# Will this change to a Trainium2 kernel pass its check?

The kernel runs 3 model parts in a row (swinl, fnetl, tinyllama) on the 8 cores of one Trainium2 chip. It is written with Tile and Bass and kept as a source tree under src/, which a build step joins into one file. The check builds it, runs it in the instruction-level simulator with the race detector on, and compares the outputs with a reference. The source before the change passes.

## The change

~~~diff
--- a/src/common/stream.py
+++ b/src/common/stream.py
@@ -1,4 +1,4 @@
-RING = 4
+RING = 3
 HEAD = 10
 PIECE = 4096
 class Stream:
--- a/src/schedule.py
+++ b/src/schedule.py
@@ -65,9 +65,9 @@
     consts.small(k, fnetl_config.EPS)
     k.rank_pool = nc.gpsimd.partition_id()
 def second_loads(k):
-    k.sp.wait(k.at["s3"])
+    k.sp.wait(k.at["s2"])
     k.stream.until("w_dn1")
-    swinl_loads.block(k, k.rank_pool, k.at["s3"])
+    swinl_loads.block(k, k.rank_pool, k.at["s2"])
     fnetl_loads.channels(k, "cos_d", k.pool_side, k.rank_pool)
 def swinl(k):
     nc = k.nc
--- a/src/swinl/attention.py
+++ b/src/swinl/attention.py
@@ -99,6 +99,7 @@
     qkv.v_out(k, 0, 6, dve)
     qkv.keys_out(k, 1, 7)
     scores(k, 2)
+    loads()
     row_max(k, 2)
     exp(k, 1)
     transpose(k, 0, 0)
@@ -108,7 +109,6 @@
     qkv.q_out(k, 2, 7, act)
     exp(k, 2)
     scores(k, 3)
-    loads()
     row_max(k, 3)
     qkv.keys(k, 2, 6)
     qkv.keys_out(k, 2, 6)
~~~

## Review

The diff lowers RING from 4 to 3 in src/common/stream.py and moves a wait and a load call from s3 to s2. This look opens the whole Stream class from that hunk. What does RING size, how are slots placed and reused, and which waits guard the reuse of a slot?

~~~text
$ cat -n src/common/stream.py | sed -n '1,70p'
1	RING = 4
2	HEAD = 10
3	PIECE = 4096
4	class Stream:
5	    def __init__(self, k):
6	        self.k, self.n, self.queue, self.begun = k, 0, [], []
7	        self.ring = [k.tc.alloc_semaphore(f"load_{i}") for i in range(RING + HEAD)]
8	    def add(self, loads):
9	        for name, dst, src in loads:
10	            rows = dst.shape[1] if len(dst.shape) == 3 else 1
11	            step = rows
12	            while step > 1 and 2 * step * dst.shape[-1] > PIECE:
13	                step = -(-step // 2)
14	            for lo in range(0, rows, step):
15	                hi = min(lo + step, rows)
16	                part = (dst, src) if rows == 1 else (dst[:, lo:hi, :], src[:, lo:hi, :])
17	                self.queue.append((name if hi == rows else None, *part))
18	    def until(self, last, *after):
19	        self.k.sp.wait(*after)
20	        while self.issue() != last:
21	            pass
22	    def pieces(self, n, *after):
23	        self.k.sp.wait(*after)
24	        for _ in range(n):
25	            self.issue()
26	    def issue(self):
27	        k = self.k
28	        name, dst, src = self.queue.pop(0)
29	        i, turn = (RING + self.n, 0) if self.n < HEAD else ((self.n - HEAD) % RING, (self.n - HEAD) // RING)
30	        self.n += 1
31	        if turn:
32	            k.sp.wait((self.ring[i], 16 * turn))
33	        k.nc.sync.dma_start(out=dst, in_=src).then_inc(self.ring[i], 16)
34	        self.begun.append((self.ring[i], 16 * (turn + 1)))
35	        if name:
36	            k.at[name], self.begun = self.begun, []
37	        return name
38	class Side:
39	    def __init__(self, k, lane, name):
40	        self.k, self.lane, self.name, self.n = k, lane, name, 0
41	    def load(self, parts, *after):
42	        sem = self.k.tc.alloc_semaphore(f"{self.name}_{self.n}")
43	        self.n += 1
44	        self.lane.wait(*after)
45	        for dst, src in parts:
46	            self.lane.e.dma_start(out=dst, in_=src).then_inc(sem, 16)
47	        return sem, 16 * len(parts)
~~~

RING sizes a semaphore ring, not memory: lines 29-33 make sync wait for the previous turn before reusing a semaphore, and lines 34-36 record (semaphore, count) per name. The second hunk is in src/schedule.py. Where are s2, s3, second_loads and stream.until ordered, and which queues do they sit on?

~~~text
$ cat -n src/schedule.py | sed -n '25,104p'
25	    with tc.tile_critical(name="stack", done=done):
26	        start(k)
27	        swinl(k)
28	        fnetl(k)
29	        tinyllama(k)
30	        k.close(done, stores.arrivals(k))
31	    stores.run(k, outs)
32	def hot(k, name="w_up1"):
33	    return k.t[name][:].rearrange("p k c -> p (k c)")[:, :512]
34	def start(k):
35	    nc, t = k.nc, k.t
36	    for loads in (
37	        swinl_loads.stream(k),
38	        swinl_loads.stream_out(k),
39	        swinl_loads.stream_mlp(k),
40	        fnetl_loads.stream_tables(k),
41	        fnetl_loads.stream(k),
42	        tiny_loads.stream_gate_up(k),
43	        tiny_loads.stream_down(k),
44	    ):
45	        k.stream.add(loads)
46	    nc.scalar.preload_act_table(ACT.Exp)
47	    swinl_loads.small(k)
48	    k.stream.until("w_k1")
49	    swinl_loads.tables(k, k.sp_side, 1, 2)
50	    swinl_loads.small_late(k)
51	    fnetl_loads.small(k)
52	    tiny_loads.small(k)
53	    k.stream.until("w_v1")
54	    consts.first(k)
55	    k.pe.wait(k.at["ident"])
56	    warm(k, 46, 7, t["ident"], 128)
57	    ln_in.normalize(k)
58	    ln_in.columns(k)
59	    warm(k, 8, 7, t["ident"], 128)
60	    consts.reversal(k)
61	    k.at["v_ones"] = k.pool.mark(nc.gpsimd.memset(t["v"][:, :, :, 32:33], 1.0))
62	    nc.gpsimd.remote_dma_hostgen_rebase()
63	    ln_in.transposed(k)
64	    consts.windows(k)
65	    consts.small(k, fnetl_config.EPS)
66	    k.rank_pool = nc.gpsimd.partition_id()
67	def second_loads(k):
68	    k.sp.wait(k.at["s3"])
69	    k.stream.until("w_dn1")
70	    swinl_loads.block(k, k.rank_pool, k.at["s3"])
71	    fnetl_loads.channels(k, "cos_d", k.pool_side, k.rank_pool)
72	def swinl(k):
73	    nc = k.nc
74	    attention.run(k, lambda: second_loads(k))
75	    k.exchange.send("x_got", k.t["x_got"][:], k.t["x_own"][:], k.at["x_own"], rearrange="R (S b) f -> S (R b) f")
76	    nc.scalar.preload_act_table(ACT.Gelu_apprx_tanh)
77	    fnetl_loads.channels(k, "sin_d", k.pool_side, k.rank_pool)
78	    k.stream.pieces(4, k.at["mix_got2_sent"], k.at["x_got_sent"])
79	    consts.one_hot(k, 7)
80	    tables.spread(k, 2)
81	    consts.mean8(k, 3)
82	    inputs.gain(k, 7)
83	    oproj.begin(k)
84	    warm(k, 10, 6, hot(k, "w_v"))
85	    mix.transpose(k, 0, 4)
86	    ln_in.more_columns(k)
87	    mix.transpose(k, 1, 5)
88	    oproj.add(k, 0)
89	    mix.transpose(k, 2, 3)
90	    oproj.add(k, 1)
91	    oproj.residual(k)
92	    oproj.add(k, 2)
93	    warm(k, 4, 7, hot(k, "w_v"))
94	    ln_mid.normalize(k)
95	    ln_mid.transposed(k)
96	    ln_mid.send(k, "c")
97	    ln_mid.to_channels(k)
98	    warm(k, 14, 7, hot(k, "w_v"))
99	    ln_mid.send(k, "d", k.at["h2cg"])
100	    k.stream.pieces(2, k.at["h2cg"], k.at["x1_1"], *(k.at[f"mix_got{m}_sent"] for m in range(3)))
101	    k.pe.wait(k.at["w_up1"])
102	    warm(k, 8, 7, hot(k))
103	    mlp.up(k, "c", (4, 5, 6))
104	    mlp.down_channels(k, (0, 1, 7))
~~~

Lines 67-71 show that second_loads waits on s3 for sync streaming up to w_dn1 and for swinl_loads.block. The stream queue order is in lines 36-45. The third hunk is in src/swinl/attention.py. Where are s2 and s3 set, what reads which tiles there, and what engine order surrounds loads()?

~~~text
$ cat -n src/swinl/attention.py | sed -n '1,80p'
1	import concourse.bass as bass
2	from src.common.lanes import copy
3	from src.common.types import ACT, AX, BF16, OP
4	from src.common.warm import warm
5	from src.swinl import mix, qkv
6	from src.swinl.config import SCORES, SUMS, TRANSPOSED, VW
7	def bias(k, p):
8	    nc, t = k.nc, k.t
9	    b0, m = SCORES[p % 2], p // 2
10	    k.take(b0, b0 + 1)
11	    k.pe.wait(k.at["flip"], k.at[f"vtab{m}"])
12	    out = k.arena.bank(b0, 2).rearrange("p (j s c) -> p j s c", j=2, s=2)
13	    for j in range(2):
14	        i = 32 * ((2 * p + j) % 4)
15	        v = t["vtab"][i : i + 32, m, :]
16	        for c in range(4):
17	            over = bass.AP(v.tensor, v.offset + 32 * (3 - c), [v.ap[0], [128, 2], [1, 256]])
18	            nc.tensor.matmul(out[32 * c : 32 * c + 32, j], lhsT=t["flip"][i : i + 32, :], rhs=over, start=True, stop=False, skip_group_check=True)
19	def dots(k, p):
20	    nc, t = k.nc, k.t
21	    m = p // 2
22	    k.pe.wait(k.at[f"q{m}"], k.at[f"k{m}"])
23	    out = k.arena.bank(SCORES[p % 2], 2).rearrange("p (j s c) -> p j s c", j=2, s=2)
24	    for j in range(2):
25	        i = 32 * ((2 * p + j) % 4)
26	        for slot in range(2):
27	            q = t["qT"][i : i + 32, m, 128 * (1 - slot) : 128 * (2 - slot)]
28	            inst = nc.tensor.matmul(out[:, j, slot], lhsT=q, rhs=t["kT"][i : i + 32, m, :], start=False, stop=True, skip_group_check=True)
29	    k.at[f"s{p}"] = k.pe.mark(inst)
30	def scores(k, p):
31	    bias(k, p)
32	    dots(k, p)
33	def row_max(k, p):
34	    nc, t = k.nc, k.t
35	    s = k.arena.bank(SCORES[p % 2], 2).rearrange("p (j c) -> p j c", c=256)
36	    k.dve.wait(k.at[f"s{p}"])
37	    k.at[f"mx{p}"] = k.dve.mark(nc.vector.tensor_reduce(out=t["mx"][:, p, :], in_=s, axis=AX.X, op=OP.max, negate=True))
38	def exp(k, p, part=(0, 1, 2, 3)):
39	    nc, t = k.nc, k.t
40	    b0 = SCORES[p % 2]
41	    s = k.arena.bank(b0, 2).rearrange("p (j c) -> p j c", c=256)
42	    k.act.wait(k.at[f"mx{p}"], *([k.at[f"tr{p - 2}_1"]] if p > 1 else []))
43	    for j in part:
44	        inst = nc.scalar.activation(t["p"][:, p % 2, j, :], s[:, j, :], ACT.Exp, bias=t["mx"][:, p, j : j + 1])
45	        if j % 2:
46	            k.at[f"p{p}_{j // 2}"] = k.act.mark(inst)
47	    if 3 in part:
48	        k.give([k.at[f"p{p}_1"]], b0, b0 + 1)
49	def transpose(k, p, j):
50	    nc, t, bank = k.nc, k.t, TRANSPOSED[p][j]
51	    if j == 0 or bank != TRANSPOSED[p][0]:
52	        k.take(bank)
53	    out = k.arena.bank(bank, dtype=BF16).rearrange("p (j c) -> p j c", c=128)
54	    k.pe.wait(k.at[f"p{p}_{j}"])
55	    for kt in range(2):
56	        for slot in range(2):
57	            inst = nc.tensor.transpose(out[:, 4 * j + 2 * kt + slot, :], t["p"][:, p % 2, 2 * j + slot, 128 * kt : 128 * kt + 128], t["ident"][:])
58	    k.at[f"tr{p}_{j}"] = k.pe.mark(inst)
59	def copy_out(k, p, *lanes):
60	    done, n = [], 8 // len(lanes)
61	    for j, lane in enumerate(lanes):
62	        bank, part = TRANSPOSED[p][j], slice(n * j, n * j + n)
63	        lane.wait(k.at[f"tr{p}_{j if len(lanes) > 1 else 1}"], *([k.at[f"av{p - 4}"]] if p > 3 else []))
64	        done.append(copy(k, lane, k.t["pT"][:, p % 4, part], k.arena.bank(bank, dtype=BF16).rearrange("p (j c) -> p j c", c=128)[:, part]))
65	        k.give(done[-1:], bank)
66	    k.at[f"pT{p}"] = done
67	def values(k, p):
68	    nc, t = k.nc, k.t
69	    m = p // 2
70	    if p % 2 == 0:
71	        k.take(SUMS[m])
72	    k.pe.wait(k.at[f"v{m}"], k.at["v_ones"])
73	    out = k.arena.bank(SUMS[m])[:, : 8 * VW].rearrange("p (s h c) -> p s h c", s=2, c=VW)
74	    for j in range(2):
75	        h = 2 * p + j
76	        k.pe.wait(k.at[f"pT{p}"][j if len(k.at[f"pT{p}"]) > 1 else 0])
77	        for slot in range(2):
78	            for kt in range(2):
79	                inst = nc.tensor.matmul(out[:, slot, h % 4, :], lhsT=t["pT"][:, p % 4, 4 * j + 2 * kt + slot, :], rhs=t["v"][:, kt, h, :], start=kt == 0, stop=kt == 1)
80	    k.at[f"av{p}"] = k.pe.mark(inst)
~~~

Lines 36-45 and 67-71 of src/schedule.py use swinl_loads for the stream lists and for block; the import is src/swinl/loads.py by the diff's path naming. Which tiles do the streamed names up to w_dn1 and the block loads write, and in what order and on which queue?

~~~text
$ cat -n src/swinl/loads.py | sed -n '1,80p'
1	import concourse.bass as bass
2	from src.swinl.config import COLS, ROWS
3	def runs(src):
4	    return src.rearrange("(p k) n -> p k n", p=128)
5	def tiled(src):
6	    return src.rearrange("(k p) n -> p k n", p=128)
7	def stream(k):
8	    t, ins = k.t, k.ins
9	    x = ins["swinl_x"]
10	    out = [(f"x{i}", t["xw"][:, i, :], x[128 * i : 128 * i + 128, :]) for i in range(2)]
11	    for m, c in enumerate((slice(0, 128), slice(128, 384))):
12	        for n in "qkv":
13	            out.append((f"w_{n}{m}", t["w_" + n][:, :, c], runs(ins["swinl_w_" + n])[:, :, c]))
14	    return out
15	def stream_out(k):
16	    return [("w_o", k.t["w_o"][:], tiled(k.ins["swinl_w_o"]))]
17	def stream_mlp(k):
18	    t, ins = k.t, k.ins
19	    return [("w_up1", t["w_up1"][:], runs(ins["swinl_w_up"])), ("w_dn1", t["w_dn1"][:], runs(ins["swinl_w_down"]))]
20	def tables(k, side, lo, n):
21	    pb = k.ins["swinl_pos_bias"][:, :]
22	    table = lambda i: bass.AP(pb.tensor, pb.offset + 2047 * (4 * lo + i) + 768, [[1, 32], [4 * 2047, n], [1, 480]])
23	    m = side.load([(k.t["vtab"][32 * i : 32 * i + 32, lo : lo + n, :], table(i)) for i in range(4)])
24	    k.at.update({f"vtab{i}": m for i in range(lo, lo + n)})
25	def small(k):
26	    t, ins = k.t, k.ins
27	    rows = [(t["rows"][3 * i : 3 * i + 3, :], ins["swinl_" + n].rearrange("(k p) -> k p", p=128)) for i, n in enumerate(ROWS)]
28	    cols = {n: (t["colb"][:, at : at + ins["swinl_" + n].shape[0] // 128], ins["swinl_" + n].rearrange("(p k) -> p k", p=128)) for n, at in COLS.items()}
29	    rows.append((t["b_v"][:], ins["swinl_b_v"][:].unsqueeze(0)))
30	    k.at["colb_in"] = k.act_side.load([cols["g_a"], cols["b_a"]] + rows)
31	    tables(k, k.act_side, 0, 1)
32	    k.late_cols = [cols[n] for n in ("g_m", "b_m", "b_up")]
33	def block(k, rank, *after):
34	    k.at["x_own"] = k.pool_side.load([(k.t["x_own"][:], k.ins["swinl_x"][bass.ds((rank % 2) * 128, 128), :])], *after)
35	def small_late(k):
36	    t, ins = k.t, k.ins
37	    flat = [(t["b_o"][:], ins["swinl_b_o"][:].unsqueeze(0)), (t["b_dn1"][:], ins["swinl_b_down"][:].unsqueeze(0))]
38	    k.at["colb"] = k.sp_side.load(k.late_cols + flat)
~~~

The two pages show s{p} is the pe mark of dots(p), after bias and dots read vtab, flip, qT and kT (attention.py 9-29); loads.py 15-19 and 33-34 show the gated writes: w_o, w_up1, w_dn1 and x_own. Those tiles need a placement, so the plan beside these files is next. Which bytes do w_o, w_up1, w_dn1 and x_own share, and with whom?

~~~text
$ cat -n src/swinl/plan.py | sed -n '1,80p'
1	from src.common.types import BF16, F32
2	DRAM = [("y0g", [768, 768], BF16)]
3	PLAN = [
4	    ("w_q", "w_in", 0, [128, 6, 384], BF16),
5	    ("w_k", "w_in", 4608, [128, 6, 384], BF16),
6	    ("w_v", "w_in", 9216, [128, 6, 384], BF16),
7	    ("vtab", "w_in", 13824, [128, 3, 480], BF16),
8	    ("w_o", "w_o", 0, [128, 6, 768], BF16),
9	    ("w_up1", "w_mlp1", 0, [128, 6, 384], BF16),
10	    ("w_dn1", "w_mlp1", 4608, [128, 3, 768], BF16),
11	    ("colb", "const", 1152, [128, 48], BF16),
12	    ("rows", "const", 1248, [6, 128], BF16),
13	    ("cols", "const", 1504, [128, 60], F32),
14	    ("b_o", "const", 1760, [1, 768], BF16),
15	    ("b_dn1", "const", 3296, [1, 768], BF16),
16	    ("st1", "const", 4832, [128, 2, 12], F32),
17	    ("mv1", "const", 4928, [128, 2, 4], F32),
18	    ("mx", "const", 4960, [128, 6, 4], F32),
19	    ("rs", "const", 5056, [128, 3, 8], F32),
20	    ("st2", "const", 5152, [128, 12], F32),
21	    ("mv2", "const", 5216, [128, 4], F32),
22	    ("xw", "w_in", 16704, [128, 2, 768], BF16),
23	    ("p", "w_in", 19776, [128, 2, 4, 256], BF16),
24	    ("xn", "w_l3", 0, [128, 2, 768], BF16),
25	    ("hT", "w_l3", 3072, [128, 6, 256], BF16),
26	    ("qT", "w_l3", 6144, [128, 3, 256], BF16),
27	    ("kT", "w_l3", 7680, [128, 3, 256], BF16),
28	    ("v", "w_l3", 9216, [128, 2, 12, 33], BF16),
29	    ("pT", "w_l3", 25088, [128, 4, 8, 128], BF16),
30	    ("mix", "w_l3", 14912, [128, 3, 2, 128], BF16),
31	    ("mix_got", "w_l3", 17984, [128, 3, 2, 128], BF16),
32	    ("mixT", "w_l3", 19520, [128, 2, 3, 4, 32], BF16),
33	    ("x_own", "w_l3", 33280, [128, 768], BF16),
34	    ("x_got", "w_l3", 21056, [128, 768], BF16),
35	    ("b_v", "w_l3", 24128, [1, 384], BF16),
36	    ("x1", "x2", 0, [128, 768], F32),
37	    ("xn2", "x2", 3072, [128, 768], BF16),
38	    ("y0", "x2", 4608, [128, 768], BF16),
39	    ("h2c", "x2", 6144, [128, 6, 48], BF16),
40	    ("h2d", "x2", 6720, [128, 6, 48], BF16),
41	    ("h2e", "x2", 7296, [128, 6, 32], BF16),
42	    ("h2cg", "w_l3", 45056, [128, 8, 6, 48], BF16),
43	    ("hidc", "w_l3", 49664, [128, 3, 3, 128], BF16),
44	    ("partc", "w_l3", 51968, [128, 6, 384], BF16),
45	    ("redc", "w_l3", 56576, [128, 6, 384], BF16),
46	    ("h2dg", "w_in", 0, [128, 8, 6, 48], BF16),
47	    ("hidd", "w_in", 4608, [128, 3, 3, 128], BF16),
48	    ("partd", "w_in", 6912, [128, 3, 768], BF16),
49	    ("reds", "w_in", 11520, [128, 768], BF16),
50	    ("rede", "w_in", 16128, [128, 2, 768], BF16),
51	    ("h2eg", "w_in", 0, [128, 8, 6, 32], BF16),
52	    ("hide", "x2", 21856, [128, 3, 2, 128], BF16),
53	    ("parte", "w_dft", 27648, [128, 2, 768], BF16),
54	    ("x1c", "w_o", 0, [128, 768], BF16),
55	    ("y0ge", "out", 0, [128, 2, 768], BF16),
56	]
~~~

Lines 8-10 and 33 of src/swinl/plan.py place w_o at region w_o 0, w_up1 and w_dn1 in w_mlp1, and x_own at w_l3 33280; pT at 25088 with 4*8*128 BF16 (8192 bytes) ends at 33280. What else over src/ lies in w_l3, w_o or w_mlp1, and where is each region sized and based?

~~~text
$ grep -rnE '"(w_l3|w_mlp1|w_o)"|\bRING\b|\bHEAD\b|\.ring\b|x_own|"s[0-9]"' src
src/swinl/plan.py:8:    ("w_o", "w_o", 0, [128, 6, 768], BF16),
src/swinl/plan.py:9:    ("w_up1", "w_mlp1", 0, [128, 6, 384], BF16),
src/swinl/plan.py:10:    ("w_dn1", "w_mlp1", 4608, [128, 3, 768], BF16),
src/swinl/plan.py:24:    ("xn", "w_l3", 0, [128, 2, 768], BF16),
src/swinl/plan.py:25:    ("hT", "w_l3", 3072, [128, 6, 256], BF16),
src/swinl/plan.py:26:    ("qT", "w_l3", 6144, [128, 3, 256], BF16),
src/swinl/plan.py:27:    ("kT", "w_l3", 7680, [128, 3, 256], BF16),
src/swinl/plan.py:28:    ("v", "w_l3", 9216, [128, 2, 12, 33], BF16),
src/swinl/plan.py:29:    ("pT", "w_l3", 25088, [128, 4, 8, 128], BF16),
src/swinl/plan.py:30:    ("mix", "w_l3", 14912, [128, 3, 2, 128], BF16),
src/swinl/plan.py:31:    ("mix_got", "w_l3", 17984, [128, 3, 2, 128], BF16),
src/swinl/plan.py:32:    ("mixT", "w_l3", 19520, [128, 2, 3, 4, 32], BF16),
src/swinl/plan.py:33:    ("x_own", "w_l3", 33280, [128, 768], BF16),
src/swinl/plan.py:34:    ("x_got", "w_l3", 21056, [128, 768], BF16),
src/swinl/plan.py:35:    ("b_v", "w_l3", 24128, [1, 384], BF16),
src/swinl/plan.py:42:    ("h2cg", "w_l3", 45056, [128, 8, 6, 48], BF16),
src/swinl/plan.py:43:    ("hidc", "w_l3", 49664, [128, 3, 3, 128], BF16),
src/swinl/plan.py:44:    ("partc", "w_l3", 51968, [128, 6, 384], BF16),
src/swinl/plan.py:45:    ("redc", "w_l3", 56576, [128, 6, 384], BF16),
src/swinl/plan.py:54:    ("x1c", "w_o", 0, [128, 768], BF16),
src/swinl/loads.py:16:    return [("w_o", k.t["w_o"][:], tiled(k.ins["swinl_w_o"]))]
src/swinl/loads.py:34:    k.at["x_own"] = k.pool_side.load([(k.t["x_own"][:], k.ins["swinl_x"][bass.ds((rank % 2) * 128, 128), :])], *after)
src/swinl/oproj.py:9:    k.pe.wait(k.at["w_o"], k.at[f"mixT{m}"])
src/swinl/oproj.py:15:                rhs=t["w_o"][:, 3 * h + m, 384 * n : 384 * n + 384],
src/schedule.py:68:    k.sp.wait(k.at["s3"])
src/schedule.py:70:    swinl_loads.block(k, k.rank_pool, k.at["s3"])
src/schedule.py:75:    k.exchange.send("x_got", k.t["x_got"][:], k.t["x_own"][:], k.at["x_own"], rearrange="R (S b) f -> S (R b) f")
src/common/arena.py:5:    "w_o": 9216,
src/common/arena.py:6:    "w_mlp1": 9216,
src/common/arena.py:9:    "w_l3": 69632,
src/common/stream.py:1:RING = 4
src/common/stream.py:2:HEAD = 10
src/common/stream.py:7:        self.ring = [k.tc.alloc_semaphore(f"load_{i}") for i in range(RING + HEAD)]
src/common/stream.py:29:        i, turn = (RING + self.n, 0) if self.n < HEAD else ((self.n - HEAD) % RING, (self.n - HEAD) // RING)
src/common/stream.py:32:            k.sp.wait((self.ring[i], 16 * turn))
src/common/stream.py:33:        k.nc.sync.dma_start(out=dst, in_=src).then_inc(self.ring[i], 16)
src/common/stream.py:34:        self.begun.append((self.ring[i], 16 * (turn + 1)))
src/tinyllama/plan.py:3:    ("w_gate", "w_l3", 0, [128, 16, 704], BF16),
src/tinyllama/plan.py:4:    ("w_up3", "w_l3", 22528, [128, 16, 704], BF16),
src/tinyllama/plan.py:5:    ("w_dn3", "w_l3", 45056, [128, 6, 2048], BF16),
(44 lines in all)
~~~

The grep, cut at 40 of 44 lines, shows w_o shared with x1c and, in the lines printed, w_mlp1 with no other plan entry, while x_own at w_l3 33280 also lies inside tinyllama's w_up3 (base 22528). Hazards: x_own against pT and w_up3, cos_d's bytes, ring counts, and pool or sync order. From the third hunk: what stands around loads(), and is s2 always set before it?

~~~text
$ cat -n src/swinl/attention.py | sed -n '81,150p'
81	def run(k, loads):
82	    dve, act = k.dve, k.act
83	    qkv.q(k, 0, 4)
84	    qkv.q_out(k, 0, 4, dve)
85	    qkv.keys(k, 0, 5)
86	    qkv.keys_out(k, 0, 5)
87	    bias(k, 0)
88	    bias(k, 1)
89	    dots(k, 0)
90	    dots(k, 1)
91	    row_max(k, 0)
92	    row_max(k, 1)
93	    exp(k, 0)
94	    qkv.v(k, 0, 6)
95	    qkv.q(k, 1, 4)
96	    qkv.keys(k, 1, 7)
97	    warm(k, 2, 5, k.t["w_q"][:].rearrange("p k c -> p (k c)")[:, :512])
98	    qkv.q_out(k, 1, 4, dve)
99	    qkv.v_out(k, 0, 6, dve)
100	    qkv.keys_out(k, 1, 7)
101	    scores(k, 2)
102	    row_max(k, 2)
103	    exp(k, 1)
104	    transpose(k, 0, 0)
105	    transpose(k, 0, 1)
106	    copy_out(k, 0, dve)
107	    qkv.q(k, 2, 7)
108	    qkv.q_out(k, 2, 7, act)
109	    exp(k, 2)
110	    scores(k, 3)
111	    loads()
112	    row_max(k, 3)
113	    qkv.keys(k, 2, 6)
114	    qkv.keys_out(k, 2, 6)
115	    transpose(k, 1, 0)
116	    transpose(k, 1, 1)
117	    copy_out(k, 1, dve)
118	    exp(k, 3)
119	    scores(k, 4)
120	    row_max(k, 4)
121	    transpose(k, 2, 0)
122	    transpose(k, 2, 1)
123	    copy_out(k, 2, dve)
124	    qkv.v(k, 1, 7)
125	    scores(k, 5)
126	    row_max(k, 5)
127	    exp(k, 4)
128	    qkv.v_out(k, 1, 7, act)
129	    values(k, 0)
130	    values(k, 1)
131	    transpose(k, 3, 0)
132	    transpose(k, 3, 1)
133	    exp(k, 5)
134	    copy_out(k, 3, dve)
135	    mix.divide(k, 0)
136	    transpose(k, 4, 0)
137	    transpose(k, 4, 1)
138	    copy_out(k, 4, dve)
139	    qkv.v(k, 2, 7)
140	    qkv.v_out(k, 2, 7, act)
141	    transpose(k, 5, 0)
142	    values(k, 2)
143	    values(k, 3)
144	    transpose(k, 5, 1)
145	    copy_out(k, 5, dve, act)
146	    mix.divide(k, 1)
147	    values(k, 4)
148	    values(k, 5)
149	    mix.divide(k, 2)
~~~

Line 101 sets s2 before the moved loads(), line 110 sets s3 after it, so the moved call names only a mark already made. cos_d, loaded at line 71 of src/schedule.py on pool_side, remains: where does channels put it, with what wait, and what shares those bytes by region in the fnetl and arena files?

~~~text
$ grep -rnE 'cos_d|def channels|, "(w_dft|x2|out|w_in|const|tables|w_mlp2|w_cos|w_sin)", [0-9]+, |^    "[a-z_0-9]+": [0-9]+,' src
src/swinl/plan.py:4:    ("w_q", "w_in", 0, [128, 6, 384], BF16),
src/swinl/plan.py:5:    ("w_k", "w_in", 4608, [128, 6, 384], BF16),
src/swinl/plan.py:6:    ("w_v", "w_in", 9216, [128, 6, 384], BF16),
src/swinl/plan.py:7:    ("vtab", "w_in", 13824, [128, 3, 480], BF16),
src/swinl/plan.py:11:    ("colb", "const", 1152, [128, 48], BF16),
src/swinl/plan.py:12:    ("rows", "const", 1248, [6, 128], BF16),
src/swinl/plan.py:13:    ("cols", "const", 1504, [128, 60], F32),
src/swinl/plan.py:14:    ("b_o", "const", 1760, [1, 768], BF16),
src/swinl/plan.py:15:    ("b_dn1", "const", 3296, [1, 768], BF16),
src/swinl/plan.py:16:    ("st1", "const", 4832, [128, 2, 12], F32),
src/swinl/plan.py:17:    ("mv1", "const", 4928, [128, 2, 4], F32),
src/swinl/plan.py:18:    ("mx", "const", 4960, [128, 6, 4], F32),
src/swinl/plan.py:19:    ("rs", "const", 5056, [128, 3, 8], F32),
src/swinl/plan.py:20:    ("st2", "const", 5152, [128, 12], F32),
src/swinl/plan.py:21:    ("mv2", "const", 5216, [128, 4], F32),
src/swinl/plan.py:22:    ("xw", "w_in", 16704, [128, 2, 768], BF16),
src/swinl/plan.py:23:    ("p", "w_in", 19776, [128, 2, 4, 256], BF16),
src/swinl/plan.py:36:    ("x1", "x2", 0, [128, 768], F32),
src/swinl/plan.py:37:    ("xn2", "x2", 3072, [128, 768], BF16),
src/swinl/plan.py:38:    ("y0", "x2", 4608, [128, 768], BF16),
src/swinl/plan.py:39:    ("h2c", "x2", 6144, [128, 6, 48], BF16),
src/swinl/plan.py:40:    ("h2d", "x2", 6720, [128, 6, 48], BF16),
src/swinl/plan.py:41:    ("h2e", "x2", 7296, [128, 6, 32], BF16),
src/swinl/plan.py:46:    ("h2dg", "w_in", 0, [128, 8, 6, 48], BF16),
src/swinl/plan.py:47:    ("hidd", "w_in", 4608, [128, 3, 3, 128], BF16),
src/swinl/plan.py:48:    ("partd", "w_in", 6912, [128, 3, 768], BF16),
src/swinl/plan.py:49:    ("reds", "w_in", 11520, [128, 768], BF16),
src/swinl/plan.py:50:    ("rede", "w_in", 16128, [128, 2, 768], BF16),
src/swinl/plan.py:51:    ("h2eg", "w_in", 0, [128, 8, 6, 32], BF16),
src/swinl/plan.py:52:    ("hide", "x2", 21856, [128, 3, 2, 128], BF16),
src/swinl/plan.py:53:    ("parte", "w_dft", 27648, [128, 2, 768], BF16),
src/swinl/plan.py:55:    ("y0ge", "out", 0, [128, 2, 768], BF16),
src/schedule.py:71:    fnetl_loads.channels(k, "cos_d", k.pool_side, k.rank_pool)
src/common/arena.py:3:    "const": 7680,
src/common/arena.py:4:    "w_in": 24576,
src/common/arena.py:5:    "w_o": 9216,
src/common/arena.py:6:    "w_mlp1": 9216,
src/common/arena.py:7:    "w_dft": 32768,
src/common/arena.py:8:    "w_mlp2": 16384,
src/common/arena.py:9:    "w_l3": 69632,
(97 lines in all)
~~~

The grep was cut at 40 of 97 lines: it gave region sizes (w_dft 32768, w_mlp2 16384, w_l3 69632) but not cos_d's placement or the channels body. Narrowed: which file places cos_d, who else lies in w_dft and w_mlp2, and where do later stream.pieces calls stand that can reach w_up3?

~~~text
$ grep -rnE 'cos_d|cos_|def channels|"w_dft"|"w_mlp2"|stream\.(pieces|until)|x_got_sent|f"\{name\}_sent"|def (wait|mark|stream|stream_[a-z_]+)\(|\+ "_sent"' src
src/swinl/plan.py:53:    ("parte", "w_dft", 27648, [128, 2, 768], BF16),
src/swinl/loads.py:7:def stream(k):
src/swinl/loads.py:15:def stream_out(k):
src/swinl/loads.py:17:def stream_mlp(k):
src/schedule.py:48:    k.stream.until("w_k1")
src/schedule.py:53:    k.stream.until("w_v1")
src/schedule.py:69:    k.stream.until("w_dn1")
src/schedule.py:71:    fnetl_loads.channels(k, "cos_d", k.pool_side, k.rank_pool)
src/schedule.py:78:    k.stream.pieces(4, k.at["mix_got2_sent"], k.at["x_got_sent"])
src/schedule.py:100:    k.stream.pieces(2, k.at["h2cg"], k.at["x1_1"], *(k.at[f"mix_got{m}_sent"] for m in range(3)))
src/schedule.py:111:    k.stream.pieces(1, k.at["redc2"])
src/schedule.py:127:    k.stream.pieces(3, k.at["yf2"])
src/schedule.py:135:    k.stream.pieces(5, k.at["xT2"])
src/schedule.py:143:    k.stream.pieces(2, k.at["red2_2"])
src/schedule.py:153:    k.stream.until("w_dn3_3", k.at["z_sent"])
src/common/arena.py:7:    "w_dft": 32768,
src/common/arena.py:8:    "w_mlp2": 16384,
src/common/lanes.py:4:    def mark(self, inst):
src/common/lanes.py:8:    def wait(self, *marks):
src/common/exchange.py:11:        k.at[name + "_sent"] = sent, k.nc.gpsimd.remote_dma_broadcast_local_sem_inc
src/common/exchange.py:12:        k.sent.append(k.at[name + "_sent"])
src/common/gather.py:8:    got, sent = k.tc.alloc_semaphore(f"{name}_got", fresh=True), k.tc.alloc_semaphore(f"{name}_sent")
src/tinyllama/plan.py:9:    ("rms_own", "w_dft", 32320, [128, 2], F32),
src/tinyllama/plan.py:10:    ("rms", "w_dft", 32352, [128, 2], F32),
src/tinyllama/plan.py:11:    ("square", "w_dft", 32384, [128, 128], BF16),
src/tinyllama/plan.py:12:    ("hT3", "w_dft", 0, [128, 16, 128], BF16),
src/tinyllama/plan.py:13:    ("th", "w_dft", 4096, [128, 704], F32),
src/tinyllama/plan.py:14:    ("hid3", "w_dft", 6912, [128, 704], BF16),
src/tinyllama/plan.py:18:    ("gated", "w_dft", 8704, [128, 704], F32),
src/tinyllama/loads.py:2:def stream_down(k):
src/tinyllama/loads.py:7:def stream_gate_up(k):
src/fnetl/tables.py:5:    k.pe.wait(k.at["cos_t"], k.at["sin_t"], k.at["ident"])
src/fnetl/plan.py:3:    ("cs", "w_dft", 0, [128, 2, 1024], BF16),
src/fnetl/plan.py:4:    ("tT", "w_dft", 4096, [128, 3, 2, 384], BF16),
src/fnetl/plan.py:5:    ("t_rows", "w_dft", 8704, [128, 2, 3, 384], BF16),
src/fnetl/plan.py:7:    ("w_up2", "w_mlp2", 0, [128, 8, 512], BF16),
src/fnetl/plan.py:8:    ("w_dn2", "w_mlp2", 8192, [128, 4, 1024], BF16),
src/fnetl/plan.py:12:    ("x1o", "w_dft", 30528, [128, 3, 96], BF16),
src/fnetl/plan.py:13:    ("xs", "w_dft", 29184, [128, 3, 128], BF16),
src/fnetl/plan.py:14:    ("pq", "w_dft", 27648, [128, 2, 384], BF16),
(54 lines in all)
~~~

The result, cut at 40 of 54 lines, shows the first pieces call after until w_dn1 waits on x_got_sent (schedule.py 78), ahead of the later pieces that reach w_up3; it did not show which tile cos_d goes into, nor channels. Restricted to src/fnetl, from line 71: where does cos_d lie, and what does channels wait for?

~~~text
$ grep -rnE 'cos|sin_|channels|side\.load|rank|name\]|def stream|return' src/fnetl
src/fnetl/tokens.py:5:    return k.t["wsel"][:, 128 - 16 * h : 256 - 16 * h]
src/fnetl/tokens.py:22:        nc.tensor.matmul(v, lhsT=t["ident"][:], rhs=t[name][:, a, :], start=False, stop=False, skip_group_check=True)
src/fnetl/tokens.py:26:    k.pe.wait(k.at[name])
src/fnetl/tokens.py:62:    return done
src/fnetl/tables.py:5:    k.pe.wait(k.at["cos_t"], k.at["sin_t"], k.at["ident"])
src/fnetl/loads.py:4:def stream_tables(k):
src/fnetl/loads.py:5:    return [(name, k.t["t_rows"][:, j], tiled(k.ins["fnetl_" + name])) for j, name in enumerate(("cos_t", "sin_t"))]
src/fnetl/loads.py:6:def stream(k):
src/fnetl/loads.py:7:    return [("w_up2", k.t["w_up2"][:], tiled(k.ins["fnetl_w_m0up"])), ("w_dn2", k.t["w_dn2"][:], runs(k.ins["fnetl_w_m0down"]))]
src/fnetl/loads.py:8:def channels(k, name, side, rank):
src/fnetl/loads.py:9:    i = ("cos_d", "sin_d").index(name)
src/fnetl/loads.py:10:    rows = lambda j: k.ins["fnetl_" + name][bass.ds(rank * 16 + 128 * j, 16), :]
src/fnetl/loads.py:11:    k.at[name] = side.load([(k.t["cs"][16 * j : 16 * j + 16, i, :], rows(j)) for j in range(8)])
src/fnetl/loads.py:16:    k.at["rows2"] = k.sp_side.load(parts)
src/fnetl/fourier.py:6:    return k.arena.bank(X[a // 2])[:, 128 * (a % 2) : 128 * (a % 2) + 128]
src/fnetl/fourier.py:48:def channels(k, a, b0, lanes):
src/fnetl/fourier.py:51:    k.pe.wait(k.at["cos_d"], k.at["sin_d"], k.at[f"pq{a}"])
~~~

channels (src/fnetl/loads.py 8-11) writes cs with no wait of its own; cs is w_dft 0, [128, 2, 1024] BF16. Open: how marks such as s2 and repeated ring semaphores in begun are waited on. From src/common/lanes.py, named by the grep: does wait drop or merge marks, and can a larger count satisfy it?

~~~text
$ cat -n src/common/lanes.py | sed -n '1,50p'
1	class Lane:
2	    def __init__(self, tc, engine, name):
3	        self.e, self.sem, self.n, self.seen = engine, tc.alloc_semaphore(f"{name}_lane"), 0, {}
4	    def mark(self, inst):
5	        inst.then_inc(self.sem, 1)
6	        self.n += 1
7	        return self.sem, self.n
8	    def wait(self, *marks):
9	        for m in marks:
10	            if isinstance(m, list):
11	                self.wait(*m)
12	                continue
13	            sem, n = m
14	            if self.seen.get(sem.num, 0) < n:
15	                self.e.wait_ge(sem, n)
16	                self.seen[sem.num] = n
17	    def then(self, inst):
18	        m = self.mark(inst)
19	        self.wait(m)
20	        return m
21	def copy(k, lane, dst, src):
22	    return lane.mark(k.nc.scalar.copy(dst, src) if lane is k.act else k.nc.vector.tensor_copy(dst, src))
~~~

The placements still rest on how the regions are laid out; src/common/arena.py was named by the grep with sizes for w_o, w_mlp1, w_dft and w_l3. Are those regions disjoint in SBUF, so that w_o, w_up1, w_dn1, x_own and cs meet no other live tile when they load after s2?

~~~text
$ cat -n src/common/arena.py | sed -n '1,60p'
1	from src.common.types import F32
2	ZONES = {
3	    "const": 7680,
4	    "w_in": 24576,
5	    "w_o": 9216,
6	    "w_mlp1": 9216,
7	    "w_dft": 32768,
8	    "w_mlp2": 16384,
9	    "w_l3": 69632,
10	    "out": 13312,
11	    "x2": 27488,
12	}
13	class Arena:
14	    def __init__(self, nc):
15	        self.nc, at, self.base = nc, 0, {}
16	        total = sum(ZONES.values())
17	        self.slab = nc.alloc_sbuf_tensor("arena_slab", [128, total // 4], F32)
18	        start = nc.sbuf_base - total
19	        for zone, size in ZONES.items():
20	            self.base[zone] = start + at
21	            at += size
22	        self.psum = nc.alloc_psum_tensor("arena_psum", [128, 8 * 512], F32)
23	        self.span = {}
24	    def put(self, name, zone, offset, shape, dtype):
25	        size = 4 if dtype == F32 else 2
26	        for n in shape[1:]:
27	            size *= n
28	        assert offset % 32 == 0 and offset + size <= ZONES[zone], (name, offset, size)
29	        t = self.nc.alloc_sbuf_tensor_at(name, list(shape), dtype, offset=self.base[zone] + offset)
30	        self.span[name] = self.base[zone] + offset, self.base[zone] + offset + size
31	        return t
32	    def aliases(self, name):
33	        lo, hi = self.span[name]
34	        return [n for n, (a, b) in self.span.items() if n != name and a < hi and lo < b]
35	    def bank(self, b, n=1, dtype=F32):
36	        ap = self.psum[:, b * 512 : (b + n) * 512]
37	        return ap if dtype == F32 else ap.bitcast(dtype)
~~~

Both answers are in: lanes.py 8-16 waits with wait_ge and skips a mark only when a count as large was already seen; arena.py 18-21 lays the zones end to end, hence disjoint. The semaphore index shift from one fewer load semaphore was not followed into lib. Does the changed kernel pass the check?

## Verdict

1. The change cuts RING from 4 to 3 and starts w_o, w_up1, w_dn1, x_own and cos_d after s2 instead of s3.
2. Ring: RING sizes semaphores only (stream.py 7, 29). Lines 31-33 make sync wait for 16*turn before the next increment, so a load's count is reached only by its own completion; lanes.py 14-16 uses wait_ge. Sync now waits for the load three back instead of four, which is stricter.
3. Blocking: s2 is marked by attention.py 101 (scores, 29), before the moved loads(). Sync and gpsimd wait on a mark already emitted, and ring waits need only earlier DMA completions. No cycle was found.
4. Bytes: zones are disjoint (arena.py 18-21). w_o shares with x1c, a later tile by its name, likely written after oproj; w_mlp1 holds w_up1 and w_dn1 alone. pT ends at 25088 + 4*8*128*2 = 33280, exactly where x_own starts. cs is w_dft 0 to 4096, with no attention tile in that zone.
5. Heaviest risk: x_own lies within w_up3 (22528 to 45056). The stream stops at w_dn1, and schedule.py 78 waits for x_got_sent before later pieces; the send (75) waits for x_own. Closed.
6. Open, weighed as small: fewer semaphores shift allocation numbers; lib was not read for this. Likely harmless.

Forecast: passes.

## The check

~~~text
tile_stack_swinl_fnetl_tinyllama.py: 37 modules, 1565 lines
Relative error of output 0 in the simulator: 4.323e-03
Relative error of output 1 in the simulator: 5.455e-03
Relative error of output 2 in the simulator: 6.903e-03
1 passed
~~~

## What the pass rests on

The check passed, which answers the question. The change's smaller ring rests on the reuse wait of stream.py 31-32, which makes sync see the earlier load of a semaphore complete. From that line: does the race detector's source in lib/concourse state when unordered increments of one semaphore are reported?

~~~text
$ grep -rnE 'SemaphoreRace|semaphore race|RaceCondition' lib/concourse
(library or docs, not printed)
~~~

The grep pointed to lib/concourse/race_detector.pyi 41-54, where a semaphore race is a kind of race condition. It did not show the rule. Around those lines: when does a semaphore with two unordered DMA increments and one wait count as a race?

~~~text
$ cat -n lib/concourse/race_detector.pyi | sed -n '85,164p'
(library or docs, not printed)
~~~

The lines read do not show the rule for two unordered increments. The trial removes stream.py 31-32 on the passing kernel. Does the race detector then report load increments that no wait separates?

With RING at 3, loads three apart share a semaphore after the first ten. In src/common/stream.py lines 31-32 make sync wait for 16*turn, the completion of the load three back, before another load may increment that semaphore. Without this wait, two loads can be in flight on the same semaphore together, so a consumer's wait for 16*(turn+1) from line 34 can be met by parts of both loads while the earlier one is incomplete. The race detector should report a semaphore race during the run.

~~~diff
--- a/src/common/stream.py
+++ b/src/common/stream.py
@@ -28,8 +28,6 @@
         name, dst, src = self.queue.pop(0)
         i, turn = (RING + self.n, 0) if self.n < HEAD else ((self.n - HEAD) % RING, (self.n - HEAD) // RING)
         self.n += 1
-        if turn:
-            k.sp.wait((self.ring[i], 16 * turn))
         k.nc.sync.dma_start(out=dst, in_=src).then_inc(self.ring[i], 16)
         self.begun.append((self.ring[i], 16 * (turn + 1)))
         if name:
~~~

The build passes, and the simulator's race detector stops the run with SemaphoreRace on one of the three reused load semaphores, load_0 to load_2, at a wait or at an increment by a later load.

~~~text
tile_stack_swinl_fnetl_tinyllama.py: 37 modules, 1563 lines
E   concourse.bass_interp.WorkerRaceCondition: Worker process crashed during simulation: 4 (exit code 1), 5 (exit code 1), 7 (exit code 1), 8 (exit code 1)
E   Worker 4 raised bass_rust.SemaphoreRace: PE (I-863) waits for semaphore $106 load_0 >= 16, which can be met by SP (I-512) (incremented it to 16) and also by SP (I-807) (incremented it to 48): on hardware the wait may pass after either.
E   (The other workers' errors are in this exception's `raised`, and on stderr.)
1 failed
~~~

## Why

In `src/common/stream.py`, `Stream.issue` gives each of the first ten loads a semaphore of its own and lets later loads take turns on `load_0` to `load_2` when `RING` is 3. From the second turn on, lines 31-32 make sync wait for `16 * turn` before the next load on that semaphore. The change keeps these lines, and the changed kernel passed. With them removed, the run stopped with `SemaphoreRace`: PE's wait for `load_0 >= 16` could be met by SP's increment to 16 and also by SP's increment to 48. No run isolates the move from `s3` to `s2`, or compares `RING` 3 with 4 without the wait.

In these runs, reused load semaphores held with sync's wait for the previous turn before each reuse, and failed without it.

Read before the verdict: src/common/stream.py:1-70, src/schedule.py:25-104, src/swinl/attention.py:1-80, src/swinl/loads.py:1-80, src/swinl/plan.py:1-80, src/swinl/attention.py:81-150, src/common/lanes.py:1-50, src/common/arena.py:1-60.
